# Will this change to a Trainium2 kernel pass its check?

The kernel runs 3 model parts in a row (internlm, longf, tinymoe) on the 8 cores of one Trainium2 chip. It is written with Tile and Bass and kept as a source tree under src/, which a build step joins into one file. The check builds it, runs it in the instruction-level simulator with the race detector on, and compares the outputs with a reference. The source before the change passes.

## The change

~~~diff
--- a/src/common/arena.py
+++ b/src/common/arena.py
@@ -18,7 +18,7 @@
     4: "q/k transposed of tiles 0..2, weights of a unit transposed; x1 transposed; norms; up, even",
     5: "scores, even units; internlm output, block 1; longf k of tile 0; longf up; gate, odd; added slices",
     6: "scores, odd units; longf q/v of tile 0; y0 turned back; longf down; up, odd",
-    7: "mix of a unit; gates of the expert layer; y0 of tile 0 turned back; longf down; rows of the expert layer (5 and 6 too); expert sum",
+    7: "mix of a unit; gates of the expert layer ahead of longf's units; y0 of tile 0 turned back; longf down; rows of the expert layer (5 and 6 too); expert sum",
 }
 class Places:
     def __init__(self, tensors):
--- a/src/longf/attend.py
+++ b/src/longf/attend.py
@@ -31,7 +31,8 @@
     return k.bank[7 - 4 * (u % 2)][0:64, 0:128]
 def mix_pe(k, u):
     t, h, n = where(u)
-    softmax.mix_pe(k, u, mix_bank(k, u), [k.t.vv[:, j, 64 * h : 64 * h + 64] for j in range(n // 128)], [(k.s.me, max(u - 1, FIRST_UNIT))])
+    free = [(k.s.gp, 3)] if u == FIRST_UNIT else [(k.s.me, max(u - 1, FIRST_UNIT))]
+    softmax.mix_pe(k, u, mix_bank(k, u), [k.t.vv[:, j, 64 * h : 64 * h + 64] for j in range(n // 128)], free)
 def mixed_dve(k, u):
     t, h, n = where(u)
     softmax.mixed(k, u, mix_bank(k, u), k.t.lmix[:, h, 128 * t : 128 * t + 128], k.nc.vector)
--- a/src/order/attention.py
+++ b/src/order/attention.py
@@ -3,15 +3,16 @@
 from src.longf import handover
 from src.longf import plan as lplan
 from src.longf import project as lproject
+from src.tinymoe import gates
 from src.tinymoe import plan as mplan
 def sp(k):
     plan.load(k)
     plan.load_output(k)
     lplan.load_heads(k)
+    mplan.load_small(k)
     plan.load_rest(k)
     mplan.load_pieces(k, 0, 1)
     lplan.load_small(k)
-    mplan.load_small(k)
     k.here = k.nc.sync.partition_id() == 0
 def pe(k):
     warm.ones_pe(k, 8, 6)
@@ -138,6 +139,7 @@
     attend.weigh_dve(k, 9)
     attend.mixed_dve(k, 8)
     attend.mixed_dve(k, 9)
+    gates.diagonal_dve(k)
     for b in range(3):
         output.block_dve(k, b)
 def pool(k):
--- a/src/order/longf.py
+++ b/src/order/longf.py
@@ -2,6 +2,7 @@
 from src.internlm import gather
 from src.internlm import output as first
 from src.longf import attend, handover, plan, project, scatter
+from src.tinymoe import gates
 from src.tinymoe import plan as mplan
 def sp(k):
     handover.out_sp(k)
@@ -12,9 +13,10 @@
 def pe(k):
     first.begin_pe(k, 1)
     first.early_pe(k)
+    gates.pe(k)
     for n in range(2):
         project.pe(k, n)
-    warm.pe(k, 2, 7)
+    warm.pe(k, 2, 0)
     for u in (10, 11, 12):
         attend.scores_pe(k, u)
     attend.turn_pe(k, 10)
@@ -43,6 +45,7 @@
     for step, u in zip("xxtxttxxtxtt", (10, 11, 10, 12, 11, 12, 13, 14, 13, 15, 14, 15)):
         (attend.exp_act if step == "x" else attend.turned_act)(k, u)
 def dve(k):
+    gates.dve(k)
     for n in range(2):
         project.dve(k, n)
     steps = {"m": attend.max_dve, "w": attend.weigh_dve, "o": attend.mixed_dve}
--- a/src/order/mlp.py
+++ b/src/order/mlp.py
@@ -2,7 +2,7 @@
 from src.internlm import deliver
 from src.internlm import output as first
 from src.longf import finish, mlp, output, parts, plan, scatter
-from src.tinymoe import enter, gates
+from src.tinymoe import enter
 from src.tinymoe import plan as mplan
 def sp(k):
     scatter.out_sp(k)
@@ -20,7 +20,6 @@
     enter.sent_sp(k, (0, 1))
 def pe(k):
     first.late_pe(k)
-    gates.pe(k)
     output.begin_pe(k)
     first.begin_pe(k, 2)
     first.block_pe(k, 2, 7)
@@ -63,9 +62,7 @@
         enter.squares_act(k)
         enter.rms_act(k)
 def dve(k):
-    gates.diagonal_dve(k)
     first.dve(k, 1)
-    gates.dve(k)
     output.dve(k)
     mlp.turned_dve(k)
     first.dve(k, 2)
--- a/src/tinymoe/gates.py
+++ b/src/tinymoe/gates.py
@@ -1,11 +1,10 @@
 from src.common.types import ALU
-from src.longf.config import FIRST_UNIT, UNITS
+from src.internlm.config import UNITS
 from src.tinymoe.config import EXPERTS, TOKENS
 def diagonal_dve(k):
     dve, t, gp = k.nc.vector, k.t, k.s.gp
     k.stream.wait(dve, "gates")
     dve.wait_ge(k.s.idl, 16)
-    dve.wait_ge(k.s.xl, 1)
     dve.tensor_copy(t.gtf, t.gt).then_inc(gp, 1)
     dve.wait_ge(gp, 1)
     for e in range(EXPERTS):
@@ -14,7 +13,7 @@
 def pe(k):
     pe, t, s = k.nc.tensor, k.t, k.s
     pe.wait_ge(s.gp, 2)
-    pe.wait_ge(s.me, FIRST_UNIT + UNITS)
+    pe.wait_ge(s.me, UNITS)
     pe.matmul(k.bank[7][:, 0 : EXPERTS * TOKENS], t.ones[0:TOKENS, :], t.diag.rearrange("t e u -> t (e u)"), start=True, stop=True).then_inc(s.gq, 1)
 def dve(k):
     dve, t, s = k.nc.vector, k.t, k.s
--- a/src/tinymoe/plan.py
+++ b/src/tinymoe/plan.py
@@ -8,7 +8,7 @@
     "sg": (R2 + 19072, (128, 2, 4, 96), F32), "hid3": (R2 + 12928, (128, 2, 4, 96), BF),
     "got": (R4, (128, 8, 96), BF), "goth": (R4 + 1536, (64, 8, 96), BF), "gm": (R4 + 6400, (128, 12), BF), "gt": (R4 + 6432, (96, 5), BF),
     "gtf": (R4 + 6464, (96, 5), F32), "gb": (R4 + 6496, (128, 5, 96), F32), "xn": (R4 + 8416, (128, 384), BF), "hown": (R4 + 9184, (64, 12, 32), BF), "hx": (R1 + 14464, (64, 3, 12, 32), BF),
-    "tb": (R4 + 9952, (96, 192), BF), "onesf": (LAST, (64, 64), F32), "pickr": (LAST + 256, (64, 32), F32), "picked": (LAST + 384, (64, 12, 32), BF), "diag": (R2 + 3712, (96, 5, 96), BF),
+    "tb": (R4 + 9952, (96, 192), BF), "onesf": (LAST, (64, 64), F32), "pickr": (LAST + 256, (64, 32), F32), "picked": (LAST + 384, (64, 12, 32), BF), "diag": (R2 + 19072, (96, 5, 96), BF),
     **{f"piece{j}": (SLOTS[j % len(SLOTS)], (128, 4, 1536) if kind == "down" else (128, 12, 512), BF) for j, (kind, _) in enumerate(PIECES)},
 }
 LOCAL = "gp gq rq xs hp hw hr hs mg mu sl sb hd dw yy pd pa sm su".split()
~~~

## Review

The change moves the expert gates from src/order/mlp.py to ahead of longf's units, moves the tile diag to R2 + 19072, and moves load_small ahead in sp. The first question is which files and lines of src/ name the gates' tiles, their semaphores gp and gq, and the diagonal.

~~~text
$ grep -rnE '\b(gtf|gt|gb|diag|gm|gp|gq|idl|ident96|load_small|gates)\b' src
src/tinymoe/gates.py:5:    dve, t, gp = k.nc.vector, k.t, k.s.gp
src/tinymoe/gates.py:6:    k.stream.wait(dve, "gates")
src/tinymoe/gates.py:7:    dve.wait_ge(k.s.idl, 16)
src/tinymoe/gates.py:9:    dve.tensor_copy(t.gtf, t.gt).then_inc(gp, 1)
src/tinymoe/gates.py:10:    dve.wait_ge(gp, 1)
src/tinymoe/gates.py:12:        last = dve.tensor_scalar(t.diag[:, e], t.ident[0:TOKENS, 0:TOKENS], t.gtf[:, e : e + 1], None, ALU.mult)
src/tinymoe/gates.py:13:    last.then_inc(gp, 1)
src/tinymoe/gates.py:16:    pe.wait_ge(s.gp, 2)
src/tinymoe/gates.py:18:    pe.matmul(k.bank[7][:, 0 : EXPERTS * TOKENS], t.ones[0:TOKENS, :], t.diag.rearrange("t e u -> t (e u)"), start=True, stop=True).then_inc(s.gq, 1)
src/tinymoe/gates.py:21:    dve.wait_ge(s.gq, 1)
src/tinymoe/gates.py:22:    dve.tensor_copy(t.gb.rearrange("p e t -> p (e t)"), k.bank[7][:, 0 : EXPERTS * TOKENS]).then_inc(s.gp, 1)
src/tinymoe/experts.py:31:    gate = t.gb[:, e].unsqueeze(1).to_broadcast([128, BLOCKS, TOKENS])
src/tinymoe/plan.py:9:    "got": (R4, (128, 8, 96), BF), "goth": (R4 + 1536, (64, 8, 96), BF), "gm": (R4 + 6400, (128, 12), BF), "gt": (R4 + 6432, (96, 5), BF),
src/tinymoe/plan.py:10:    "gtf": (R4 + 6464, (96, 5), F32), "gb": (R4 + 6496, (128, 5, 96), F32), "xn": (R4 + 8416, (128, 384), BF), "hown": (R4 + 9184, (64, 12, 32), BF), "hx": (R1 + 14464, (64, 3, 12, 32), BF),
src/tinymoe/plan.py:11:    "tb": (R4 + 9952, (96, 192), BF), "onesf": (LAST, (64, 64), F32), "pickr": (LAST + 256, (64, 32), F32), "picked": (LAST + 384, (64, 12, 32), BF), "diag": (R2 + 3712, (96, 5, 96), BF),
src/tinymoe/plan.py:14:LOCAL = "gp gq rq xs hp hw hr hs mg mu sl sb hd dw yy pd pa sm su".split()
src/tinymoe/plan.py:31:def load_small(k):
src/tinymoe/plan.py:32:    k.stream.load("gates", (k.t.gt, k.ins["tinymoe_gates"][:]))
src/tinymoe/plan.py:33:    k.stream.load("gm", (k.t.gm, k.ins["tinymoe_g_m"].rearrange("(p c) -> p c", c=CHUNKS)))
src/tinymoe/enter.py:72:    k.stream.wait(dve, "gm")
src/tinymoe/enter.py:76:        dve.tensor_tensor(t.h[:, r], rows, t.gm.unsqueeze(2).to_broadcast([128, CHUNKS, ROWS]), ALU.mult).then_inc(k.s.hs, 1)
src/internlm/turn.py:6:        pe.wait_ge(k.s.idl, 16)
src/internlm/plan.py:16:LOCAL = "idl con sq tx xe acc rp ra ve kt ke sc mx ex rc nm pt te pv me ob yb0 oo ys nt nv".split()
src/internlm/deliver.py:8:    pe.wait_ge(s.gp, 3)
src/common/arena.py:21:    7: "mix of a unit; gates of the expert layer; y0 of tile 0 turned back; longf down; rows of the expert layer (5 and 6 too); expert sum",
src/common/consts.py:16:    k.nc.scalar.dma_start(k.t.ident, k.nc.inline_tensor(np.eye(128, dtype=ml_dtypes.bfloat16), name="identity")[:]).then_inc(k.s.idl, 16)
src/order/mlp.py:5:from src.tinymoe import enter, gates
src/order/mlp.py:23:    gates.pe(k)
src/order/mlp.py:66:    gates.diagonal_dve(k)
src/order/mlp.py:68:    gates.dve(k)
src/order/attention.py:13:    lplan.load_small(k)
src/order/attention.py:14:    mplan.load_small(k)
src/longf/plan.py:26:def load_small(k):
~~~

The diff gives R2 + 3712 and R2 + 19072 as the old and new starts of diag, with tiles (96, 5, 96) of bfloat16, so 960 bytes on each of 96 partitions. The question is which other tiles src/ places in R2 and R4, by offset and shape.

~~~text
$ grep -rnE 'R[1-4]\b.*\(|CONST|LAST' src
src/tinymoe/plan.py:1:from src.common.arena import LAST, R1, R2, R4, SLOTS
src/tinymoe/plan.py:7:    "h": (R1 + 41600, (128, 3, 12, 32), BF), "y2": (R2 + 28288, (96, 1536), BF), "part": (R2 + 3712, (128, 12, 96), BF),
src/tinymoe/plan.py:8:    "sg": (R2 + 19072, (128, 2, 4, 96), F32), "hid3": (R2 + 12928, (128, 2, 4, 96), BF),
src/tinymoe/plan.py:9:    "got": (R4, (128, 8, 96), BF), "goth": (R4 + 1536, (64, 8, 96), BF), "gm": (R4 + 6400, (128, 12), BF), "gt": (R4 + 6432, (96, 5), BF),
src/tinymoe/plan.py:10:    "gtf": (R4 + 6464, (96, 5), F32), "gb": (R4 + 6496, (128, 5, 96), F32), "xn": (R4 + 8416, (128, 384), BF), "hown": (R4 + 9184, (64, 12, 32), BF), "hx": (R1 + 14464, (64, 3, 12, 32), BF),
src/tinymoe/plan.py:11:    "tb": (R4 + 9952, (96, 192), BF), "onesf": (LAST, (64, 64), F32), "pickr": (LAST + 256, (64, 32), F32), "picked": (LAST + 384, (64, 12, 32), BF), "diag": (R2 + 3712, (96, 5, 96), BF),
src/schedule.py:8:    ("last", experts.LAST, None, {"y1": "y1d"}, ("y0 rest", "y1", "y2")),
src/internlm/output.py:4:LAST = (6, 7)
src/internlm/output.py:35:        for b in (3, 4) if rank(arm) not in LAST else ():
src/internlm/output.py:39:        for b, lo in ((6, 12), (3, 0), (4, 0)) if rank(arm) in LAST else ((6, 12),):
src/internlm/plan.py:6:    "gain": (R1, (128, 16), BF), "cs": (R1 + 32, (128, 2, 5, 64), BF), "ssq": (R1 + 1312, (128, 8), F32), "rms": (R1 + 1344, (128, 8), F32),
src/internlm/plan.py:7:    "lnv": (R1 + 1376, (128, 8), F32), "stat": (R1 + 1408, (128, 16, 4), F32), "rot": (R1 + 1664, (128, 2, 4, 3, 64), F32),
src/internlm/plan.py:8:    "qk": (R1 + 7808, (128, 2, 3, 128), BF), "qkT": (R1 + 9344, (128, 3, 640), BF), "v": (R1 + 13184, (128, 5, 128), BF), "hT": (R1 + 14464, (128, 2, 16, 128), BF),
src/internlm/plan.py:9:    "p": (R1 + 22656, (128, 2, 640), BF), "pn": (R1 + 25216, (128, 2, 640), BF), "pT": (R1 + 27776, (128, 2, 640), BF),
src/internlm/plan.py:10:    "mine": (R1 + 30336, (128, 5, 256), BF), "xo": (R1 + 32896, (128, 1024), BF), "xo0": (R1 + 34944, (32, 1024), BF),
src/internlm/plan.py:11:    "yT": (R1 + 36992, (128, 8, 128), BF), "yT0": (R1 + 39040, (128, 8, 32), BF), "yn": (R1 + 39552, (128, 1024), BF), "yn0": (R1 + 30336, (32, 1024), BF),
src/internlm/plan.py:12:    "junk": (R4, (128, 2048), BF),
src/common/arena.py:2:CONST = 16512
src/common/arena.py:3:R1 = CONST + 3136
src/common/arena.py:10:LAST = C + 3 * PIECE
src/common/arena.py:11:assert LAST + 1152 <= 229344
src/common/arena.py:12:SLOTS = [A, A + PIECE, A + 2 * PIECE, R1 + 1664, *(zone + n * PIECE for zone in (B, C) for n in range(3))]
src/common/consts.py:3:from src.common.arena import CONST
src/common/consts.py:8:    "ident": (CONST, (128, 128), BF), "ones": (CONST + 256, (128, 128), BF), "causal": (CONST + 512, (128, 128), BF),
src/common/consts.py:9:    "near": (CONST + 768, (128, 128), BF), "far": (CONST + 1024, (128, 128), BF), "zero": (CONST + 1280, (128, 128), BF),
src/common/consts.py:10:    "pair": (CONST + 1536, (128, 128), F32), "pick": (CONST + 2048, (128, 64), BF), "place": (CONST + 2176, (128, 192), BF),
src/common/consts.py:11:    "eps6": (CONST + 2560, (128, 1), F32), "eps5": (CONST + 2592, (128, 1), F32), "quarter": (CONST + 2624, (128, 128), BF),
src/common/consts.py:12:    "rep": (CONST + 2880, (128, 128), BF),
src/order/experts.py:37:ARRIVAL, LAST = (deliver.arrived_sp,), (deliver.rest_sp, finish.arrived_sp)
src/longf/plan.py:6:    "q": (R2, (128, 2, 256), BF), "kk": (R2 + 1024, (128, 2, 384), BF), "vv": (R2 + 2560, (128, 3, 192), BF),
src/longf/plan.py:7:    "lx": (R2 + 3712, (128, 2, 2, 3, 128), BF), "lown": (R2 + 8320, (128, 2, 3, 64), BF), "lmix": (R2 + 9088, (64, 3, 256), BF),
src/longf/plan.py:8:    "mixo": (R2 + 10624, (128, 6, 64), BF), "tmp": (R2 + 11392, (128, 384), F32), "x1": (R2 + 12928, (128, 384), F32),
src/longf/plan.py:9:    "x1b": (R2 + 14464, (128, 384), BF), "x1T": (R2 + 15232, (128, 3, 2, 64), BF), "xg": (R2 + 16000, (128, 4, 3, 2, 64), BF), "hid": (R2 + 19072, (128, 6, 256), BF),
src/longf/plan.py:10:    "part2": (R2 + 22144, (128, 2, 768), BF), "w3": (R2 + 22144, (128, 6, 128), BF), "got2": (R2 + 28288, (128, 4, 384), BF), "x1l": (R2 + 31360, (128, 384), BF),
src/longf/plan.py:11:    "y1b": (R2 + 34432, (128, 384), BF), "rows": (R2 + 35200, (128, 1536), BF), "vec": (R2 + 38272, (128, 4, 384), BF),
src/longf/plan.py:12:    "bn": (R2 + 41408, (128, 6), F32), "mv": (R2 + 41440, (128, 2), F32),
src/longf/plan.py:13:    "ln": (R2 + 41472, (128, 8), F32),
~~~

The change puts gates.pe after first.early_pe in src/order/longf.py and gates.dve first on its vector list. This read asks which instructions surround them on each engine of that file.

~~~text
$ cat -n src/order/longf.py | sed -n '1,75p'
1	from src.common import warm
2	from src.internlm import gather
3	from src.internlm import output as first
4	from src.longf import attend, handover, plan, project, scatter
5	from src.tinymoe import plan as mplan
6	def sp(k):
7	    handover.out_sp(k)
8	    mplan.load_pieces(k, 1, 2)
9	    plan.load_output(k)
10	    mplan.load_pieces(k, 2, 3)
11	    plan.load_up(k)
12	def pe(k):
13	    first.begin_pe(k, 1)
14	    first.early_pe(k)
15	    for n in range(2):
16	        project.pe(k, n)
17	    warm.pe(k, 2, 7)
18	    for u in (10, 11, 12):
19	        attend.scores_pe(k, u)
20	    attend.turn_pe(k, 10)
21	    first.block_pe(k, 1, 5, 0, 6)
22	    attend.turn_pe(k, 11)
23	    attend.mix_pe(k, 10)
24	    first.block_pe(k, 1, 5, 6, 12)
25	    attend.turn_pe(k, 12)
26	    attend.mix_pe(k, 11)
27	    first.block_pe(k, 1, 5, 12, 16)
28	    attend.mix_pe(k, 12)
29	    for u in (13, 14, 15):
30	        attend.scores_pe(k, u)
31	    first.block_pe(k, 1, 6, 0, 4)
32	    attend.turn_pe(k, 13)
33	    first.block_pe(k, 1, 6, 4, 8)
34	    attend.turn_pe(k, 14)
35	    attend.mix_pe(k, 13)
36	    first.block_pe(k, 1, 6, 8, 12)
37	    attend.turn_pe(k, 15)
38	    attend.mix_pe(k, 14)
39	    attend.mix_pe(k, 15)
40	def act(k):
41	    for n in range(2):
42	        project.act(k, n)
43	    for step, u in zip("xxtxttxxtxtt", (10, 11, 10, 12, 11, 12, 13, 14, 13, 15, 14, 15)):
44	        (attend.exp_act if step == "x" else attend.turned_act)(k, u)
45	def dve(k):
46	    for n in range(2):
47	        project.dve(k, n)
48	    steps = {"m": attend.max_dve, "w": attend.weigh_dve, "o": attend.mixed_dve}
49	    for step, u in zip("mmwmwowoommwmwowoo", (10, 11, 10, 12, 11, 10, 12, 11, 12, 13, 14, 13, 15, 14, 13, 15, 14, 15)):
50	        steps[step](k, u)
51	def pool(k):
52	    handover.sent_pool(k)
53	    handover.halo_pool(k)
54	    gather.first_pool(k)
55	    scatter.pool(k)
56	PROGRAMS = (sp, pool, pe, act, dve)
~~~

The change drops the gates from src/order/mlp.py. This read asks what stands around the three dropped lines on each engine of that file.

~~~text
$ cat -n src/order/mlp.py | sed -n '1,80p'
1	from src.common import warm
2	from src.internlm import deliver
3	from src.internlm import output as first
4	from src.longf import finish, mlp, output, parts, plan, scatter
5	from src.tinymoe import enter, gates
6	from src.tinymoe import plan as mplan
7	def sp(k):
8	    scatter.out_sp(k)
9	    plan.load_down(k)
10	    mplan.load_parts(k, 3, 0, 2)
11	    mlp.out_sp(k)
12	    mplan.load_parts(k, 3, 2, 6)
13	    mplan.load_pieces(k, 4, 5)
14	    mplan.load_parts(k, 5, 0, 3)
15	    parts.out_sp(k)
16	    mplan.load_parts(k, 5, 3, 6)
17	    mplan.load_pieces(k, 6, 7)
18	    enter.sent_sp(k, (2,))
19	    mplan.load_parts(k, 7, 0, 2)
20	    enter.sent_sp(k, (0, 1))
21	def pe(k):
22	    first.late_pe(k)
23	    gates.pe(k)
24	    output.begin_pe(k)
25	    first.begin_pe(k, 2)
26	    first.block_pe(k, 2, 7)
27	    output.pe(k)
28	    first.first_pe(k, 0, 1)
29	    output.pair_pe(k)
30	    first.first_pe(k, 1, 4)
31	    mlp.turn_pe(k)
32	    first.first_pe(k, 4, 8)
33	    warm.pe(k, 1, 5)
34	    deliver.pe(k)
35	    for q in range(3):
36	        mlp.up_pe(k, q)
37	    for tile in range(2):
38	        for q in range(3):
39	            mlp.down_pe(k, tile, q)
40	    parts.begin_pe(k)
41	    warm.pe(k, 3, 5)
42	    parts.add_pe(k)
43	    finish.pe(k)
44	    for _ in enter.owners(k.nc.tensor):
45	        warm.pe(k, 4, 5)
46	        enter.pick_pe(k)
47	        enter.pair_pe(k)
48	        warm.pe(k, 3, 5)
49	        enter.spread_scale_pe(k)
50	        warm.pe(k, 15, 5)
51	    enter.idle_pe(k, 16, 5)
52	def act(k):
53	    output.act(k)
54	    k.nc.scalar.preload_act_table_set("gelu_apprx_tanh_and_others")
55	    deliver.act(k)
56	    for q in range(3):
57	        mlp.gelu_act(k, q)
58	    k.nc.scalar.preload_act_table_set("natural_log_exp_and_others")
59	    for tile in range(2):
60	        parts.copy(k, tile, k.nc.scalar)
61	    finish.act(k)
62	    for _ in enter.owners(k.nc.scalar):
63	        enter.squares_act(k)
64	        enter.rms_act(k)
65	def dve(k):
66	    gates.diagonal_dve(k)
67	    first.dve(k, 1)
68	    gates.dve(k)
69	    output.dve(k)
70	    mlp.turned_dve(k)
71	    first.dve(k, 2)
72	    output.rest_dve(k)
73	    for tile in range(2):
74	        parts.copy(k, tile, k.nc.vector)
75	    finish.dve(k)
76	    for _ in enter.owners(k.nc.vector):
77	        enter.picked_dve(k)
78	        enter.scale_dve(k)
79	        enter.scaled_dve(k)
80	def pool(k):
~~~

The diff puts gates.pe after first.early_pe and warm.pe on bank 0, and the hazards are: bank 0 under that warm.pe, bank 7 between unit 9, gates, unit 10 and deliver.pe, bytes under diag, and blocked engines. What does each function in src/internlm/output.py wait for and use?

~~~text
$ cat -n src/internlm/output.py | sed -n '1,80p'
1	from src.common.matmul import accumulate
2	from src.common.routes import IDS, rank
3	from src.internlm.config import BLOCKS, CHUNKS, FIRST, MIX0_IN, MIX1_IN, STEPS, UNITS, block
4	LAST = (6, 7)
5	def blocks(k, n):
6	    lo, hi, bank = STEPS[n]
7	    return k.bank[bank][:, 0 : 128 * (hi - lo)].rearrange("p (b t) -> p b t", t=128)
8	def one(k, n, b):
9	    return blocks(k, n)[:, b - STEPS[n][0]] if n else k.bank[STEPS[0][2][b]][:, 0:128]
10	def first_blocks(k):
11	    return k.bank[STEPS[2][2]][:, 128 : 128 + FIRST * BLOCKS].rearrange("p (b t) -> p b t", t=FIRST)
12	def begin_pe(k, n):
13	    pe, t, s, (lo, hi, _) = k.nc.tensor, k.t, k.s, STEPS[n]
14	    if n == 0:
15	        k.stream.wait(pe, "xo", "wo_first")
16	        pe.wait_ge(s.ex, UNITS)
17	    elif n == 1:
18	        k.stream.wait(pe, "wo_rest")
19	        pe.wait_ge(s.te, UNITS)
20	    else:
21	        pe.wait_ge(s.ys, 1)
22	    for b in range(lo, hi):
23	        pe.matmul(one(k, n, b), block(t.xo, b), t.ident, start=n == 0 or b == lo, stop=False, skip_group_check=True)
24	    if n == 0:
25	        pe.wait_ge(s.x1r1, MIX1_IN)
26	def block_pe(k, n, b, first=0, end=CHUNKS):
27	    t = k.t
28	    pairs = ((block(t.wo[:, c], b), t.mixT[:, c // 2, c % 2]) for c in range(first, end))
29	    last = accumulate(k.nc.tensor, one(k, n, b), pairs, new=False, done=end == CHUNKS)
30	    if n == 0:
31	        last.then_inc(k.s.ob, 1)
32	    return last
33	def early_pe(k):
34	    for arm in k.nc.tensor.switch_core_id(n=IDS):
35	        for b in (3, 4) if rank(arm) not in LAST else ():
36	            block_pe(k, 1, b)
37	def late_pe(k):
38	    for arm in k.nc.tensor.switch_core_id(n=IDS):
39	        for b, lo in ((6, 12), (3, 0), (4, 0)) if rank(arm) in LAST else ((6, 12),):
40	            last = block_pe(k, 1, b, lo)
41	        last.then_inc(k.s.oo, 1)
42	def first_pe(k, lo, hi):
43	    pe, t, y = k.nc.tensor, k.t, first_blocks(k)
44	    if lo == 0:
45	        pe.wait_ge(k.s.x1r0, MIX0_IN)
46	    for b in range(lo, hi):
47	        x, ident = block(t.xo0, b), t.ident[0:FIRST, 0:FIRST]
48	        pe.matmul(y[:, b], x, ident, start=False, stop=False, skip_group_check=True)
49	        last = accumulate(pe, y[:, b], ((block(t.wo[:, c], b), t.mixT0[:, c // 2, c % 2]) for c in range(CHUNKS)), new=False)
50	    if hi == BLOCKS:
51	        last.then_inc(k.s.oo, 1)
52	def block_dve(k, b):
53	    dve, s = k.nc.vector, k.s
54	    dve.wait_ge(s.ob, b + 1)
55	    dve.tensor_copy(k.t.yT[:, b], one(k, 0, b)).then_inc(s.yb0, 1)
56	def dve(k, n):
57	    dve, t, (lo, hi, _) = k.nc.vector, k.t, STEPS[n]
58	    dve.wait_ge(k.s.oo, n)
59	    last = dve.tensor_copy(t.yT[:, lo:hi], blocks(k, n))
60	    if n == 2:
61	        last = dve.tensor_copy(t.yT0, first_blocks(k))
62	    last.then_inc(k.s.ys, 1)
~~~

The diff changes warm.pe(k, 2, 7) to warm.pe(k, 2, 0) in src/order/longf.py. What does src/common/warm.py write into the named bank, and does it wait for anything?

~~~text
$ cat -n src/common/warm.py | sed -n '1,40p'
1	def ones_pe(k, count, bank):
2	    k.nc.tensor.wait_ge(k.s.con, 1)
3	    rows = k.t.ones.unsqueeze(1).to_broadcast([128, 4, 128])
4	    for _ in range(count):
5	        k.nc.tensor.matmul(k.bank[bank], k.t.ones, rows, start=True, stop=True)
6	def pe(k, count, bank):
7	    rows = k.t.ident.unsqueeze(1).to_broadcast([128, 4, 128])
8	    for _ in range(count):
9	        k.nc.tensor.matmul(k.bank[bank], k.t.ident, rows, start=True, stop=True)
~~~

The first grep showed a wait on gp at 3 in src/internlm/deliver.py line 8, and the diff lets gp reach 3 before the units of longf. What bank does that function write, and which other waits does it make?

~~~text
$ cat -n src/internlm/deliver.py | sed -n '1,50p'
1	from src.common.exchange import send
2	from src.common.routes import CORES, EIGHT, IDS, rank, to_any
3	from src.internlm.config import BLOCKS, FIRST, MIX1_OUT, columns_of, tile_of
4	from src.internlm.gather import sent_first
5	def pe(k):
6	    pe, t, s = k.nc.tensor, k.t, k.s
7	    pe.wait_ge(s.ys, 2)
8	    pe.wait_ge(s.gp, 3)
9	    for src, bank, n in ((t.yT, 6, 128), (t.yT0, 7, FIRST)):
10	        for b in range(BLOCKS):
11	            last = pe.transpose(k.bank16[bank][0:n, 128 * b : 128 * b + 128], src[:, b], t.ident)
12	        last.then_inc(s.nt, 1)
13	def act(k):
14	    a, t, s = k.nc.scalar, k.t, k.s
15	    a.wait_ge(s.x1s, MIX1_OUT)
16	    sent_first(k, a)
17	    for n, (dst, bank, rows) in enumerate(((t.yn, 6, 128), (t.yn0, 7, FIRST))):
18	        a.wait_ge(s.nt, n + 1)
19	        src = k.bank16[bank][0:rows]
20	        a.copy(dst[:, 0:384].rearrange("t (q b) -> t b q", b=3), src[:, 0:384].rearrange("t (b q) -> t b q", b=3))
21	        a.copy(dst[:, 384:1024], src[:, 384:1024]).then_inc(s.nv, 1)
22	def pool(k, ranks):
23	    g, t, s = k.nc.gpsimd, k.t, k.s
24	    for arm in g.switch_core_id(n=IDS):
25	        me = rank(arm)
26	        if me not in ranks:
27	            continue
28	        g.wait_ge(s.nv, 2)
29	        first = FIRST * (tile_of(me) - 1)
30	        for lo, at, n in columns_of(me):
31	            send(g, to_any(arm, 0), t.y0[128 * tile_of(me) : 128 * tile_of(me) + 128, lo : lo + n], t.yn[:, at : at + n], s.y0r, s.y0s)
32	            send(g, to_any(arm, 0), t.y0[first : first + FIRST, lo : lo + n], t.yn0[:, at : at + n], s.y0r, s.y0s)
33	def arrived_sp(k):
34	    sp, s = k.nc.sync, k.s
35	    sp.wait_ge(s.y0s, EIGHT * 4)
36	    for arm in sp.switch_core_id(n=IDS):
37	        if rank(arm) == 0:
38	            sp.wait_ge(s.y0r, EIGHT * CORES * 4)
39	    sp.clobber_nop([sp.lower_ap(k.t.y0)])
40	    sp.nop().then_inc(s.y0d, 1)
41	def rest_sp(k):
42	    for arm in k.nc.sync.switch_core_id(n=IDS):
43	        if rank(arm) == 0:
44	            k.nc.sync.wait_ge(k.s.pa, 2)
~~~

The diff changes the wait of mix_pe for the first unit in src/longf/attend.py. Which banks do the units of longf use for scores, turned weights and mixes, and on which counts do they wait?

~~~text
$ cat -n src/longf/attend.py | sed -n '1,50p'
1	from src.common import softmax
2	from src.common.consts import RANKED
3	from src.longf.config import FIRST_UNIT, HALO, HEADS
4	def where(u):
5	    t, h = divmod(u - FIRST_UNIT, HEADS)
6	    return t, h, 256 + 128 * t
7	def scores_bank(k, u):
8	    return k.bank[(5, 6, 0)[(u - FIRST_UNIT) % 3]]
9	def scores_pe(k, u):
10	    t, h, n = where(u)
11	    if u == FIRST_UNIT:
12	        free = [(k.s.ld, 2), (k.s.la, 2), (k.s.con, RANKED)]
13	    else:
14	        free = {1: [], 2: [(k.s.yb0, 1)]}.get(u - FIRST_UNIT, [(k.s.ex, u - 2)])
15	    if u == FIRST_UNIT + HEADS:
16	        free = [*free, (k.s.x2h, HALO)]
17	    rows, b = slice(64 * (h % 2), 64 * (h % 2) + 64), h // 2
18	    masks = [(k.t.near, 128)] if t == 0 else [(k.t.far, 0), (k.t.near, 256)]
19	    softmax.scores_pe(k, u, scores_bank(k, u), [(k.t.q[rows, b, 128 * t : 128 * t + 128], k.t.kk[rows, b, 0:n], 0)], masks, free)
20	def max_dve(k, u):
21	    softmax.max_dve(k, u, scores_bank(k, u), where(u)[2])
22	def exp_act(k, u):
23	    softmax.exp_act(k, u, scores_bank(k, u), where(u)[2])
24	def weigh_dve(k, u):
25	    softmax.weigh_dve(k, u, where(u)[2])
26	def turn_pe(k, u):
27	    softmax.turn_pe(k, u, where(u)[2], k.bank16[4 - 2 * (u % 2)], [(k.s.te, u - 1)])
28	def turned_act(k, u):
29	    softmax.turned(k, u, where(u)[2], k.bank16[4 - 2 * (u % 2)], k.nc.scalar)
30	def mix_bank(k, u):
31	    return k.bank[7 - 4 * (u % 2)][0:64, 0:128]
32	def mix_pe(k, u):
33	    t, h, n = where(u)
34	    softmax.mix_pe(k, u, mix_bank(k, u), [k.t.vv[:, j, 64 * h : 64 * h + 64] for j in range(n // 128)], [(k.s.me, max(u - 1, FIRST_UNIT))])
35	def mixed_dve(k, u):
36	    t, h, n = where(u)
37	    softmax.mixed(k, u, mix_bank(k, u), k.t.lmix[:, h, 128 * t : 128 * t + 128], k.nc.vector)
~~~

block_dve of src/internlm/output.py reads its bank before it raises yb0, warm.pe has no wait, and the diagonal stands before block_dve, so gp at 2 does not order them. On which counts does project.pe, which stands between, wait?

~~~text
$ cat -n src/longf/project.py | sed -n '1,70p'
1	from src.common.matmul import accumulate
2	from src.common.types import ACT, ALU
3	from src.longf.config import B_3, B_K, B_Q, B_V, CHUNKS, SCALE, X_IN
4	ORDER = (1, 0)
5	KBANK, QBANK = (2, 5), (3, 6)
6	def join_pool(k):
7	    g, t = k.nc.gpsimd, k.t
8	    k.stream.wait(g, "heads")
9	    for n, w in enumerate((t.wq2, t.wk2)):
10	        g.tensor_copy(t.w3[:, :, 64 * n : 64 * n + 64], w[:, :, 128:192]).then_inc(k.s.wj, 1)
11	def pe(k, n):
12	    pe, t, s, l = k.nc.tensor, k.t, k.s, ORDER[n]
13	    if n == 0:
14	        k.stream.wait(pe, "heads", "biases")
15	        pe.wait_ge(s.ex, 10)
16	        pe.wait_ge(s.yb0, 3)
17	        pe.wait_ge(s.wj, 2)
18	    ones, row = t.ones[64:65, :], lambda at, lo, hi: t.rows[64:65, at + lo : at + hi]
19	    kacc, qacc = k.bank[KBANK[n]], k.bank[QBANK[n]]
20	    biases = [(kacc[:, 0:128], row(B_K, 0, 128), ones), (kacc[:, 128:256], row(B_3, 0, 128), ones), (qacc[:, 0:128], row(B_Q, 0, 128), ones), (qacc[:, 128:320], ones, row(B_V, 0, 192))]
21	    for j, (out, left, right) in enumerate(biases):
22	        pe.matmul(out, left, right, start=j % 2 == 0, stop=False, skip_group_check=True)
23	    x = [t.lx[:, l, c // 3, c % 3] for c in range(CHUNKS)]
24	    order = [c + h for c in range(3) for h in (0, 3)]
25	    for n, c in enumerate(order):
26	        if n % 2 == 0:
27	            pe.wait_ge(getattr(s, f"x2r{l}{c}"), X_IN)
28	        ends = n == CHUNKS - 1
29	        pe.matmul(kacc[:, 0:128], t.wk2[:, c, 0:128], x[c], start=False, stop=ends, skip_group_check=True)
30	        last = pe.matmul(kacc[:, 128:256], t.w3[:, c], x[c], start=False, stop=ends, skip_group_check=True)
31	    last.then_inc(s.lk, 1)
32	    accumulate(pe, qacc[:, 0:128], ((t.wq2[:, c, 0:128], x[c]) for c in order), new=False)
33	    accumulate(pe, qacc[:, 128:320], ((x[c], t.wv2[:, c]) for c in order), new=False).then_inc(s.lq, 1)
34	def dve(k, n):
35	    dve, t, l, acc = k.nc.vector, k.t, ORDER[n], k.bank[KBANK[n]]
36	    here = slice(128 * l, 128 * l + 128)
37	    dve.wait_ge(k.s.lk, n + 1)
38	    dve.tensor_copy(t.kk[:, 0, here], acc[:, 0:128])
39	    dve.tensor_copy(t.kk[0:64, 1, here], acc[64:128, 128:256])
40	    dve.tensor_scalar(t.q[0:64, 1, here], acc[0:64, 128:256], SCALE, None, ALU.mult).then_inc(k.s.ld, 1)
41	def act(k, n):
42	    a, t, l, acc = k.nc.scalar, k.t, ORDER[n], k.bank[QBANK[n]]
43	    a.wait_ge(k.s.lq, n + 1)
44	    a.activation(t.q[:, 0, 128 * l : 128 * l + 128], acc[:, 0:128], ACT.Copy, scale=SCALE)
45	    a.copy(t.vv[:, l], acc[:, 128:320]).then_inc(k.s.la, 1)
~~~

The functions of src/internlm/output.py pick banks through STEPS and count through UNITS, which gates.pe now imports from src/internlm/config.py. What are the values of STEPS, UNITS and FIRST there?

~~~text
$ cat -n src/internlm/config.py | sed -n '1,50p'
1	TOKENS, WIDTH, HEAD = 640, 2048, 128
2	TILES = 5
3	CHUNKS = 16
4	GROUP = 2
5	SCALE = 0.088388348
6	UNITS = TILES * GROUP
7	FIRST = 32
8	RANGES = ((0, 384), (768, 640))
9	BLOCKS = 8
10	STEPS = ((0, 3, (0, 5, 2)), (3, 7, 1), (7, 8, 1))
11	MIX0_IN, MIX1_IN = 8 * 2, 4 * 8 + 4 * 4
12	MIX0_OUT, MIX1_OUT = 8 * 2, 2 * 2 * 8 + 2 * 2 * 4
13	def block(ap, b):
14	    return ap[:, 0:384].rearrange("p (q b) -> p b q", b=3)[:, b] if b < 3 else ap[:, 128 * b : 128 * b + 128]
15	def tile_of(rank):
16	    return 1 + rank // 2
17	def columns_of(rank):
18	    (a, n), (b, m) = RANGES
19	    return [(a + n * (rank % 2), 0, n), (b + m * (rank % 2), n, m)]
~~~

The units of longf hand their free lists to src/common/softmax.py. On which counts do mix_pe, turn_pe, scores_pe and mixed wait and what do they raise there?

~~~text
$ cat -n src/common/softmax.py | sed -n '1,75p'
1	from src.common.matmul import accumulate
2	from src.common.types import ACT, ALU, X
3	def scores_pe(k, u, s, parts, masks, free):
4	    pe = k.nc.tensor
5	    for sem, value in free:
6	        pe.wait_ge(sem, value)
7	    todo = [(a, b, lo, True) for a, b, lo in parts] + [(k.t.ident, m, lo, False) for m, lo in masks]
8	    for n, (a, b, lo, new) in enumerate(todo):
9	        last = pe.matmul(s[:, lo : lo + b.shape[-1]], a, b, start=new, stop=n == len(todo) - 1, skip_group_check=True)
10	    last.then_inc(k.s.sc, 1)
11	def max_dve(k, u, s, n):
12	    k.nc.vector.wait_ge(k.s.sc, u + 1)
13	    k.nc.vector.tensor_reduce(k.t.stat[:, u, 0:1], s[:, 0:n], X, ALU.max, negate=True).then_inc(k.s.mx, 1)
14	def exp_act(k, u, s, n):
15	    act = k.nc.scalar
16	    if u >= 2:
17	        act.wait_ge(k.s.nm, u - 1)
18	    act.wait_ge(k.s.mx, u + 1)
19	    act.activation(k.t.p[:, u % 2, 0:n], s[:, 0:n], ACT.Exp, bias=k.t.stat[:, u, 0:1], accum_out=k.t.stat[:, u, 1:2]).then_inc(k.s.ex, 1)
20	def weigh_dve(k, u, n):
21	    dve = k.nc.vector
22	    dve.wait_ge(k.s.ex, u + 1)
23	    dve.reciprocal(k.t.stat[:, u, 2:3], k.t.stat[:, u, 1:2]).then_inc(k.s.rc, 1)
24	    if u >= 2:
25	        dve.wait_ge(k.s.pt, u - 1)
26	    dve.wait_ge(k.s.rc, u + 1)
27	    dve.tensor_scalar(k.t.pn[:, u % 2, 0:n], k.t.p[:, u % 2, 0:n], k.t.stat[:, u, 2:3], None, ALU.mult).then_inc(k.s.nm, 1)
28	def turn_pe(k, u, n, bank, free):
29	    pe = k.nc.tensor
30	    for sem, value in free:
31	        pe.wait_ge(sem, value)
32	    pe.wait_ge(k.s.nm, u + 1)
33	    for lo in range(0, n, 128):
34	        last = pe.transpose(bank[:, lo : lo + 128], k.t.pn[:, u % 2, lo : lo + 128], k.t.ident)
35	    last.then_inc(k.s.pt, 1)
36	def turned(k, u, n, bank, engine):
37	    if u >= 2:
38	        engine.wait_ge(k.s.pv, u - 1)
39	    engine.wait_ge(k.s.pt, u + 1)
40	    copy = engine.tensor_copy if engine is k.nc.vector else engine.copy
41	    copy(k.t.pT[:, u % 2, 0:n], bank[:, 0:n]).then_inc(k.s.te, 1)
42	def mix_pe(k, u, mix, values, free):
43	    pe = k.nc.tensor
44	    for sem, value in free:
45	        pe.wait_ge(sem, value)
46	    pe.wait_ge(k.s.te, u + 1)
47	    accumulate(pe, mix, ((v, k.t.pT[:, u % 2, 128 * j : 128 * j + 128]) for j, v in enumerate(values))).then_inc(k.s.pv, 1)
48	def mixed(k, u, mix, dst, engine):
49	    engine.wait_ge(k.s.pv, u + 1)
50	    copy = engine.tensor_copy if engine is k.nc.vector else engine.copy
51	    copy(dst, mix).then_inc(k.s.me, 1)
~~~

The arena text gives bank 5 to the up step of longf and bank 7 to its down step, after mixes in banks 3 and 7. Which waits do the functions of src/longf/mlp.py make before they write those banks and hid?

~~~text
$ cat -n src/longf/mlp.py | sed -n '1,70p'
1	from src.common.exchange import send_all
2	from src.common.matmul import accumulate
3	from src.common.routes import IDS, order, rank
4	from src.common.types import ACT
5	from src.longf.config import CHUNKS, FIRST_UNIT, HALF, HIDDEN, MATES, UNITS, X1_IN
6	ROWS = (2, 3, 5)
7	def turn_pe(k):
8	    pe, s = k.nc.tensor, k.s
9	    pe.wait_ge(s.te, FIRST_UNIT + UNITS)
10	    pe.wait_ge(s.xb, 1)
11	    for c in range(3):
12	        last = pe.transpose(k.bank16[4][:, 128 * c : 128 * c + 128], k.t.x1b[:, 128 * c : 128 * c + 128], k.t.ident)
13	    last.then_inc(s.xt, 1)
14	def turned_dve(k):
15	    k.nc.vector.wait_ge(k.s.xt, 1)
16	    k.nc.vector.tensor_copy(k.t.x1T.rearrange("p c h t -> p (c h t)"), k.bank16[4][:, 0:HALF]).then_inc(k.s.xv, 1)
17	def share_pool(k):
18	    g, t, s = k.nc.gpsimd, k.t, k.s
19	    for arm in g.switch_core_id(n=IDS):
20	        g.wait_ge(s.xv, 1)
21	        me = rank(arm)
22	        own = (t.xg[:, me % MATES].rearrange("p c h t -> p (c h t)"), t.x1T.rearrange("p c h t -> p (c h t)"), 0)
23	        send_all(g, arm, {peer: [own] for peer in order(me)[::2]}, s.x4r, s.x4s)
24	def out_sp(k):
25	    k.nc.sync.wait_ge(k.s.xv, 1)
26	def up_pe(k, q):
27	    pe, t, s, acc = k.nc.tensor, k.t, k.s, k.bank[ROWS[q]]
28	    if q == 0:
29	        k.stream.wait(pe, "bup", "wu")
30	        pe.wait_ge(s.me, FIRST_UNIT + UNITS)
31	    for f in range(2):
32	        lo = 128 * (2 * q + f)
33	        ones = t.ones[0:1, :].unsqueeze(1).to_broadcast([1, 2, 128])
34	        pe.matmul(acc[:, 256 * f : 256 * f + 256], t.rows[0:1, lo : lo + 128], ones, start=f == 0, stop=False, skip_group_check=True)
35	    if q == 0:
36	        pe.wait_ge(s.x4r, X1_IN)
37	    for f in range(2):
38	        lo = 128 * (2 * q + f)
39	        pairs = ((t.wu[:, c, lo : lo + 128], t.xg[:, :, c % 3, c // 3]) for c in range(CHUNKS))
40	        last = accumulate(pe, acc[:, 256 * f : 256 * f + 256], pairs, new=False)
41	    last.then_inc(s.up, 1)
42	def gelu_act(k, q):
43	    k.nc.scalar.wait_ge(k.s.up, q + 1)
44	    k.nc.scalar.activation(k.t.hid[:, 2 * q : 2 * q + 2].rearrange("p f t -> p (f t)"), k.bank[ROWS[q]], ACT.Gelu_apprx_tanh).then_inc(k.s.ge, 1)
45	def output_of(k, tile):
46	    return k.every[:, 6 * tile : 6 * tile + 2].rearrange("p b n -> p (b n)")[:, 0:768]
47	def down_pe(k, tile, q):
48	    pe, t, s, y = k.nc.tensor, k.t, k.s, output_of(k, tile)
49	    parts = ((0, 512), (512, 768))
50	    if q == 0:
51	        if tile == 0:
52	            pe.wait_ge(s.xf, 1)
53	            pe.wait_ge(s.ys, 2)
54	            k.stream.wait(pe, "bdown", "wd")
55	        else:
56	            pe.wait_ge(s.nv, 2)
57	        for lo, hi in parts:
58	            pe.matmul(y[:, lo:hi], t.quarter[32:33, :], t.rows[32:33, lo:hi], start=True, stop=False, skip_group_check=True)
59	    pe.wait_ge(s.ge, q + 1)
60	    for f in (2 * q, 2 * q + 1):
61	        for lo, hi in parts:
62	            last = pe.matmul(y[:, lo:hi], t.hid[:, f, 128 * tile : 128 * tile + 128], t.wd[:, f, lo:hi], start=False, stop=f == HIDDEN - 1, skip_group_check=True)
63	    if q == 2:
64	        last.then_inc(s.dn, 1)
~~~

project.pe waits for yb0 at 3 ahead of the moved warm.pe, which closes bank 0, and up_pe keeps its own wait for me at 16. deliver.pe now meets gp at 3 early, so bank 7 has to be ordered after mixed_dve(14) by another wait, such as those for ys at 1 in begin_pe and at 2 in deliver.pe. The last question is whether the changed kernel passes the check.

## Verdict

1. The change runs the gates ahead of longf's units, moves diag to R2 + 19072, loads gt and gm earlier and warms bank 0 instead of 7.
2. Bytes: diag takes 5*96*2 = 960 bytes, inside hid, and leaves lx. xg ends at 16000 + 3072 = 19072. gelu_act writes hid after up, raised on PE after gates.pe.
3. Bank 0: warm.pe has no wait, but project.pe (line 16) waits for yb0 at 3 ahead of it, so block_dve has read block 0.
4. Bank 7 before: gates.pe waits for me at 10, covering mixes 8 and 9. mix_pe(10) waits for gp at 3, after gates.dve's read; unit 12 waits for me at 11.
5. Bank 7 after: gp at 3 no longer covers mixed_dve(14) for deliver.pe. ys at 2 does: first.dve(k, 2) follows it on the Vector engine. That engine finishing in order is the point left open; the old diagonal, with one increment for five writes, likely shows it.
6. Other banks: up_pe waits for me at 16, mix_pe(15) for te at 16.
7. Blocking: the diagonal precedes block_dve, and PE reaches gates.pe needing te at 10 and wo_rest. No cycle appears.

Forecast: passes.

## The check

~~~text
tile_stack_internlm_longf_tinymoe.py: 44 modules, 1685 lines
Relative error of output 0 in the simulator: 3.439e-03
Relative error of output 1 in the simulator: 5.693e-03
Relative error of output 2 in the simulator: 6.909e-03
1 passed
~~~

## What the pass rests on

The changed kernel passed with relative errors of 3.439e-03, 5.693e-03 and 6.909e-03. Between gates.pe and warm.pe, project.pe waits for yb0 and the x2r counts. Does src/longf/handover.py raise the x2r counts from anything behind gates.dve on the Vector engine?

~~~text
$ cat -n src/longf/handover.py | sed -n '1,45p'
1	from src.common.exchange import send_all
2	from src.common.routes import IDS, order, rank
3	from src.internlm.config import tile_of
4	from src.longf.config import HALO, LOCAL_TILE, LOCAL_TOKEN, X_IN, X_OUT
5	def pool(k, b):
6	    g, t, s = k.nc.gpsimd, k.t, k.s
7	    for arm in g.switch_core_id(n=IDS):
8	        g.wait_ge(s.yb0, b + 1)
9	        me = rank(arm)
10	        l = LOCAL_TILE[me // 4][tile_of(me)]
11	        send_all(g, arm, {peer: [(t.lx[:, l, me % 2, b], t.yT[:, b], 0)] for peer in order(me)[::2]}, getattr(s, f"x2r{l}{b}"), s.x2s)
12	def halo_pool(k):
13	    g, t, s = k.nc.gpsimd, k.t, k.s
14	    for arm in g.switch_core_id(n=IDS):
15	        g.wait_ge(s.ld, 1)
16	        g.wait_ge(s.la, 1)
17	        me = rank(arm)
18	        inner = [(t.kk[:, 0, 256:384], t.kk[:, 0, 128:256], 0), (t.kk[0:64, 1, 256:384], t.kk[0:64, 1, 128:256], 0), (t.vv[:, 2], t.vv[:, 1], 0)]
19	        send_all(g, arm, {me ^ 4: inner}, s.x2h, s.x2hs)
20	        for l in range(2):
21	            for b in range(3):
22	                g.wait_ge(getattr(s, f"x2r{l}{b}"), X_IN)
23	        l, lo = divmod(LOCAL_TOKEN[me], 128)
24	        g.tensor_copy(t.lown, t.lx[:, l, :, :, lo : lo + 64]).then_inc(s.xl, 1)
25	def out_sp(k):
26	    for arm in k.nc.sync.switch_core_id(n=IDS):
27	        if rank(arm) < 4:
28	            k.nc.sync.wait_ge(k.s.yb0, 3)
29	        else:
30	            k.nc.sync.wait_ge(k.s.ld, 1)
31	            k.nc.sync.wait_ge(k.s.la, 1)
32	def halo_out_sp(k):
33	    k.nc.sync.wait_ge(k.s.x2hs, HALO)
34	def sent_pool(k):
35	    k.nc.gpsimd.wait_ge(k.s.x2s, X_OUT)
~~~

src/longf/handover.py waits for yb0 in line 8 and sends yT into lx in line 11; the Vector engine raises yb0 ahead of gates.dve, so the x2r counts carry nothing of that copy. Does the check report a race once warm.pe in src/order/longf.py writes bank 7 again instead of bank 0?

The choice of bank 0 in warm.pe keeps the warming matmuls off the gates' product in bank 7 until gates.dve has copied it to gb. On bank 7 they would follow gates.pe on the tensor engine with waits between them for yb0, ex, wj and x2r, none raised behind gates.dve; gp at 3 is first awaited by mix_pe of unit 10, later. The matmul write and the Vector engine's read of one bank would then be unordered, so the race detector should stop the run.

~~~diff
--- a/src/order/longf.py
+++ b/src/order/longf.py
@@ -16,7 +16,7 @@
     gates.pe(k)
     for n in range(2):
         project.pe(k, n)
-    warm.pe(k, 2, 0)
+    warm.pe(k, 2, 7)
     for u in (10, 11, 12):
         attend.scores_pe(k, u)
     attend.turn_pe(k, 10)
~~~

Data race: the race detector reports the warming matmul's write to bank 7 against the Vector engine's copy of the gates from bank 7, likely as RaceCondition or PsumBankConflict.

~~~text
tile_stack_internlm_longf_tinymoe.py: 44 modules, 1685 lines
E   concourse.bass_interp.WorkerRaceCondition: Worker process crashed during simulation: 5 (exit code 1), 6 (exit code 1), 7 (exit code 1), 8 (exit code 1)
E   Worker 5 raised bass_rust.PsumBankConflict: PSUM bank conflict (core 4): PE WRITE(banks) and the earlier DVE READ(banks) both use PSUM bank 7, partitions 0-31, and nothing orders them: the earlier instruction is DVE instruction #81 and engine PE is only synchronized with DVE instructions through #80. Two engines may not access one 2048-byte PSUM bank within the same 32-partition quadrant at the same time, reads included and whether or not their bytes overlap (here partitions 0-127 on DVE and 0-127 on PE): the bank is one single-ported RAM per partition and the hardware does not arbitrate. On trn2 the NEFF runs to completion and NRT reports TRAINIUM_NC_ERROR_TYPE_PSUM_COLLISION (NRT_EXEC_COMPLETED_WITH_ERR, code 1004), a colliding read can return corrupted data and a colliding Activation or DVE write is mostly dropped; measured for every pairing of a PE write, an Activation read or write and a DVE read or write in one block, clean across quadrants and across banks. Order the two with a semaphore wait, or put them on different banks. (neuron-cc's scheduler fences such pairs, in a p
E   Prior Instruction I-15214 : DVE TensorCopy wait:S[go1]>=1 out=[dt.float32@timed_kernel/gb_175_set:[[480, 128], [1, 480]]] in=[dt.float32@banks_set+3584:[[4096, 128], [1, 480]]]  update:S[gp]++1 layer=timed_kernel
E   Current Instruction I-15064 :  PE Matmult out=[dt.float32@banks_set+3584:[[4096, 128], [1, 512]]] in=[dt.bfloat16@timed_kernel/ident_94_set:[[128, 128], [0, 4], [1, 128]], dt.bfloat16@timed_kernel/ident_94_set:[[128, 128], [1, 128]]] start_tensor_calc=True stop_tensor_calc=True tile_size=(128, 128) tile_position=(0, 0)  layer=timed_kernel
E   Prior READ AP: PhysicalAccessPattern(ap=[[4096, 128], [1, 480]], offset=3584, dtype=dt.float32, dynamic_ap_info=None, memref='banks', memsetref='banks_set', shape_register=None, bass_ap=None)
E   Current WRITE AP: PhysicalAccessPattern(ap=[[4096, 128], [1, 512]], offset=3584, dtype=dt.float32, dynamic_ap_info=None, memref='banks', memsetref='banks_set', shape_register=None, bass_ap=None)
E   Prior Instruction Traceback:
E     File "test_sim_stack_internlm_longf_tinymoe.py", line 1161, in test_tile_stack_internlm_longf_tinymoe
E       _rtest()
E     File "test_sim_stack_internlm_longf_tinymoe.py", line 867, in test_tile_stack_internlm_longf_tinymoe
E       _ret = tile_stack_internlm_longf_tinymoe_kernel(tc, ins, outs)
E     File "src/main.py:45, in tile_stack_internlm_longf_tinymoe_kernel
E       section(k, name, programs, begun and getattr(k.s, begun), {n: getattr(k.s, sem) for n, sem in outputs.items()})
E     File "src/main.py:25, in section
E       program(k)
E     File "src/order/longf.py:48, in order_longf__dve
E       tinymoe_gates__dve(k)
E     File "src/tinymoe/gates.py:21, in tinymoe_gates__dve
E       dve.tensor_copy(t.gb.rearrange("p e t -> p (e t)"), k.bank[7][:, 0 : tinymoe_config__EXPERTS * tinymoe_config__TOKENS]).then_inc(s.gp, 1)
E   Current Instruction Traceback:
E     File "test_sim_stack_internlm_longf_tinymoe.py", line 1161, in test_tile_stack_internlm_longf_tinymoe
E       _rtest()
E     File "test_sim_stack_internlm_longf_tinymoe.py", line 867, in test_tile_stack_internlm_longf_tinymoe
E       _ret = tile_stack_internlm_longf_tinymoe_kernel(tc, ins, outs)
E     File "src/main.py:45, in tile_stack_internlm_longf_tinymoe_kernel
E       section(k, name, programs, begun and getattr(k.s, begun), {n: getattr(k.s, sem) for n, sem in outputs.items()})
E     File "src/main.py:25, in section
E       program(k)
E     File "src/order/longf.py:19, in order_longf__pe
E       common_warm__pe(k, 2, 7)
E     File "src/common/warm.py:9, in common_warm__pe
E       k.nc.tensor.matmul(k.bank[bank], k.t.ident, rows, start=True, stop=True)
E   (The other workers' errors are in this exception's `raised`, and on stderr.)
1 failed
~~~

## Why

In src/order/longf.py, gates.pe now writes bank 7 before longf's units, and gates.dve copies it to gb, raising gp to 3. The warm.pe behind project.pe has no wait of its own. On bank 0 it follows project.pe's wait for yb0 at 3, and block_dve had read block 0 before that count; this version passed. With only its bank set back to 7, the run ended in PsumBankConflict: PE was synchronized with DVE through #80, while the gates' copy was #81. That isolates the choice of bank; the runs do not isolate diag's new place, the gp wait in mix_pe or deliver.pe's wait for ys at 2. In these versions, this warm.pe held on a bank whose preceding Vector reads came before the third yb0 increment, and failed where one came after it, unawaited by PE.

Read before the verdict: src/order/longf.py:1-75, src/order/mlp.py:1-80, src/internlm/output.py:1-80, src/common/warm.py:1-40, src/internlm/deliver.py:1-50, src/longf/attend.py:1-50, src/longf/project.py:1-70, src/internlm/config.py:1-50, src/common/softmax.py:1-75, src/longf/mlp.py:1-70.
